# Will this change to a Trainium2 kernel pass its check?

The kernel runs 3 model parts in a row (internvit, dcn, santa) on the 8 cores of one Trainium2 chip. It is written with Tile and Bass and kept as a source tree under src/, which a build step joins into one file. The check builds it, runs it in the instruction-level simulator with the race detector on, and compares the outputs with a reference. The source before the change passes.

## The change

~~~diff
--- a/src/dcn/finish.py
+++ b/src/dcn/finish.py
@@ -49,10 +49,12 @@
         f.finish(t, p.y1, k.c.ident)
         f.finish(z, p.h2all, d.bn, d.bd3, k.stream.slot("d23"))
         keep(k, f, p, s.every1["A"], m)
-def run_rows(k, d, s, i, pair):
-    p = d.parts[i]
-    with k.flows.section("dcn_rows_" + p.name) as f:
-        if i == 1:
-            k.nc.scalar.preload_act_table_set(LOG_EXP)
-        f.finish(rows(k, f, d, p, [pair[:, b, :] for b in range(2)], s.every1[p.name]), pair, k.c.eps5)
+def run_others(k, d, s):
+    pp = k.arena.pp
+    with k.flows.section("dcn_rows") as f:
+        k.nc.scalar.preload_act_table_set(LOG_EXP)
+        c = rows(k, f, d, d.parts[2], [pp[3][:, 0, :]], s.every1["C"])
+        b = rows(k, f, d, d.parts[1], [pp[2][:, i, :] for i in range(2)], s.every1["B"])
+        f.finish(c, pp[3])
+        f.finish(b, pp[2], k.c.eps5)
 
--- a/src/internvit/enter.py
+++ b/src/internvit/enter.py
@@ -10,7 +10,6 @@
         k.stream.issue(f, "d1")
         turn, proj = Turn(k, f, v), Project(k, f, v)
         vbank = [pp[2][:, i, :].rearrange("p (b c) -> p b c", b=4) for i in range(2)]
-        proj.scale_weights()
         turn.block(2)
         turn.block(3)
         proj.lift()
@@ -61,7 +60,6 @@
         f.finish(proj.done[0, 1, 1], v.rsb)
         f.finish(proj.done["v", 1], v.rscol)
         f.finish(proj.const, v.head, v.tail, k.c.rest, k.c.turn)
-        f.finish(proj.scaled, v.gain, v.wraw)
         f.finish(turned, v.cols1, v.cols1b)
         f.finish(att.rowed, v.mneg, v.ws, v.pk1, k.c.ones, k.c.neg)
 
--- a/src/internvit/ln1.py
+++ b/src/internvit/ln1.py
@@ -18,11 +18,11 @@
     k.nc.scalar.preload_act_table_set(LOG_EXP)
     f.finish(k.late.load(f, f.act, k.sems.late), v.pk1)
     quarter(0)
-    k.spid = k.nc.sync.partition_id()
-    xl = f.load(f.sp, k.sems.own[0], v.xl[:], x[bass.ds(k.spid * P, P), :])
     weights = [f.load(f.sp, k.sems.w[b], v.wraw[:, b], ins[cfg.N + "w_" + n].rearrange("(p j) c -> p j c", p=P)) for b, n in enumerate("qkv")]
     for mark in weights:
         f.finish(mark, v.wraw)
+    k.spid = k.nc.sync.partition_id()
+    xl = f.load(f.sp, k.sems.own[0], v.xl[:], x[bass.ds(k.spid * P, P), :])
     for i in range(1, 4):
         quarter(i)
     pairs = x[0:384, :].rearrange("(n t) c -> t n c", t=2)
@@ -34,18 +34,23 @@
     with k.flows.section("vit_padding") as f:
         f.finish(f.dve.tick(k.nc.vector.memset(v.srall[:], 0.0)), v.srall)
         f.finish(f.dve.tick(k.nc.vector.memset(v.lift[:], 0.0)), v.lift)
-def statistics(k, v, between):
+def statistics(k, v, prepare):
     nc, c, pp = k.nc, k.c, k.arena.pp
     with k.flows.section("vit_statistics") as f:
         xl, e, weights = start_loads(k, f, v)
         fixed_parts(k, f, v)
         warm(k, pp[1][:, 0, :], 16)
+        turn = Turn(k, f, v)
+        f.pe.wait(v.loaded[0])
+        turn.block(0)
+        turn.block(1)
+        warm(k, pp[1][:, 0, :], 24)
         m = f.dve.tick(nc.vector.memset(v.bsel[:], 0.0))
         f.dve.wait(m, e)
         nc.vector.tensor_copy(v.gain[:], v.gb[:, 0, :])
-        m = f.dve.tick(nc.vector.tensor_copy(v.bsel[:, :, 3:6], v.gb[:, 1, :].unsqueeze(2).broadcast_to([P, cfg.KB, 3])))
-        f.finish(m, v.bsel, v.gain, v.gb, v.brow)
-        bsel = m
+        bsel = f.dve.tick(nc.vector.tensor_copy(v.bsel[:, :, 3:6], v.gb[:, 1, :].unsqueeze(2).broadcast_to([P, cfg.KB, 3])))
+        f.finish(bsel, v.bsel, v.gain, v.gb, v.brow)
+        prepare(f, bsel, *weights)
         f.dve.wait(statistics_of(k, f, v.st6, v.xl, 2, xl))
         m = aggregate(k, f, [v.mr[:, 0:2]], [v.st6[:]])
         f.act.wait(m)
@@ -58,12 +63,6 @@
         nc.vector.tensor_copy(v.t9[:, :, 2], v.mr[:])
         f.dve.wait(m)
         m = f.dve.tick(nc.vector.tensor_sub(v.t9[:, :, 1], v.mr[:], v.t9[:, :, 0]))
-        turn = Turn(k, f, v)
-        f.pe.wait(v.loaded[0])
-        turn.block(0)
-        turn.block(1)
-        warm(k, pp[1][:, 0, :], 24)
-        between(f, bsel, *weights)
         f.pe.wait(m)
         out = pp[2][0:ROWS, 0, 0:P]
         t = f.pe.tick(nc.tensor.matmul(out, v.t9[:].rearrange("p a b -> p (a b)"), c.ident[:], start=True, stop=True))
--- a/src/internvit/qkv.py
+++ b/src/internvit/qkv.py
@@ -1,16 +1,23 @@
 from src.internvit import config as cfg
 from src.internvit.ln1 import ROWS
 from src.common.pe import accumulate
-from src.common.types import ALU, P
+from src.common.types import ACT, ALU, P
 def lift_rows(k):
     return k.arena.pp[2][0:ROWS, 1, 0:384]
-def bias_rows(k, f, v, *ready):
+def prepare(k, f, v, bsel, *weights):
     nc, c, out = k.nc, k.c, lift_rows(k)
-    f.pe.wait(*ready)
+    f.pe.wait(bsel, *weights)
     for j in range(cfg.KB):
         nc.tensor.matmul(out, v.bsel[:, j, :], v.wraw[:, :, j, :], start=j == 0, stop=False)
     m = f.pe.tick(nc.tensor.matmul(out, c.pos[0:1, :], v.brow[0:1, :, :], start=False, stop=False))
     f.finish(m, v.wraw, v.bsel, v.brow, c.pos, k.arena.pp[2])
+    f.act.wait(bsel, *weights)
+    f.dve.wait(*weights)
+    for j in range(4):
+        a = nc.scalar.activation(v.ws[:, :, j, :], v.wraw[:, :, j, :], ACT.Identity, scale=v.gain[:, j : j + 1])
+        d = nc.vector.tensor_scalar(v.ws[:, :, 4 + j, :], v.wraw[:, :, 4 + j, :], v.gain[:, 4 + j : 5 + j], None, ALU.mult)
+    for m in (f.act.tick(a), f.dve.tick(d)):
+        f.finish(m, v.ws, v.wraw, v.gain)
 class Project:
     def __init__(self, k, f, v):
         self.k, self.f, self.v, self.done = k, f, v, {}
@@ -18,14 +25,8 @@
         self.halves = [rows[:, cfg.HALF * h : cfg.HALF * (h + 1)].rearrange("p (n t) -> p t n", t=2) for h in range(2)]
     def rows(self, half, b):
         return self.halves[half][:, b // 2, P * (b % 2) : P * (b % 2) + P]
-    def scale_weights(self):
-        f, v, nc = self.f, self.v, self.k.nc
-        for j in range(cfg.KB):
-            ins = nc.vector.tensor_scalar(v.ws[:, :, j, :], v.wraw[:, :, j, :], v.gain[:, j : j + 1], None, ALU.mult)
-        self.scaled = f.dve.tick(ins)
     def lift(self):
         f, v, nc, c, out = self.f, self.v, self.k.nc, self.k.c, lift_rows(self.k)
-        f.pe.wait(self.scaled)
         for j in range(cfg.KB):
             ins = nc.tensor.matmul(out, c.neg[:], v.ws[:, :, j, :], start=False, stop=j == cfg.KB - 1)
         m = f.pe.tick(ins)
@@ -48,7 +49,7 @@
     def heads(self, i, half, bank, xt, blocks=range(cfg.KB)):
         f, v, nc = self.f, self.v, self.k.nc
         s = slice(half * cfg.HALF, (half + 1) * cfg.HALF)
-        f.pe.wait(self.scaled, *xt)
+        f.pe.wait(*xt)
         for j in blocks:
             nc.tensor.matmul(bank, v.ws[:, i, j, :], v.xnT[:, j, s], start=j == 0, stop=False)
     def close(self, i, half, bank):
@@ -63,7 +64,7 @@
             self.done[i, half, h] = f.dve.tick(ins)
     def values(self, half, bank, xt, part):
         f, v, nc = self.f, self.v, self.k.nc
-        f.pe.wait(self.scaled, *xt, self.const)
+        f.pe.wait(*xt, self.const)
         for b in (2 * part, 2 * part + 1):
             p = half * 4 + b
             terms = [(v.xnT[:, j, p * P : (p + 1) * P], v.ws[:, 2, j, :]) for j in range(cfg.KB)]
--- a/src/santa/mlp.py
+++ b/src/santa/mlp.py
@@ -23,7 +23,7 @@
         f.pe.wait(c.summed)
         banks = [pp[i // 2][:, i % 2, :].rearrange("p (m q) -> p m q", m=2) for i in range(4)]
         hid = up(k, f, s, norm, banks, statistics, keep)
-        k.stream.issue(f, "sd3", norm.h[2])
+        k.stream.issue(f, "sd3", norm.h[6])
         blocks = s.yall[:].rearrange("p r m t -> p (r m) t")
         for i in range(2):
             m = f.dve.tick(nc.vector.tensor_copy(s.res[:, i : i + 1, :], blocks[:, bass.ds(k.pid + 8 * i, 1), :]))
--- a/src/schedule.py
+++ b/src/schedule.py
@@ -18,7 +18,7 @@
         internvit(k, line, v, m, d, s, att)
         tokens(k, line, m, d, s, dcn(k, line, m, d, s))
 def internvit(k, line, v, m, d, s, att):
-    ln1.statistics(k, v, lambda f, *ready: qkv.bias_rows(k, f, v, *ready))
+    ln1.statistics(k, v, lambda f, *ready: qkv.prepare(k, f, v, *ready))
     line.gather(v.srall[0 : ln1.ROWS], v.sr[0 : ln1.ROWS], "R p c -> S p R c")
     enter.run(k, v, att)
     enter.to_owners(line, v.mixa, v.gotA)
@@ -78,16 +78,15 @@
     vmlp.total_b(k, m)
     smlp.own_rows(k, s, m)
     line.to_first(own_rows(s, m, "B"))
-    finish.run_rows(k, d, s, 1, k.arena.pp[0])
-    line.to_first(rows(s, b))
-    for what in ("1A", "0A", "0B", "1B"):
+    for what in ("1A", "0A", "0B"):
         store(k, s, what)
     smlp.run_down(k, s)
     line.swap(s.got0, s.part0, "R p s t -> s p R t")
     line.swap(s.got1, s.part1, "R p s t -> s p R t")
-    finish.run_rows(k, d, s, 2, k.arena.pp[2])
-    line.to_first(rows(s, c))
-    store(k, s, "1C")
+    finish.run_others(k, d, s)
+    for p in (c, b):
+        line.to_first(rows(s, p))
+        store(k, s, "1" + p.name)
     for i in range(2):
         reduce(k, s, i)
         y2 = ((s.every2a[i], P, s.y2a[i]), (s.every2b[i], 64, s.y2b[i]))
~~~

## Review

The diff moves the weight scaling from enter.py into qkv.prepare, drops the waits on self.scaled, replaces finish.run_rows by finish.run_others, and reorders the loads. This look at src/schedule.py, the last file of the diff, asks in which order the sections run.

~~~text
$ cat -n src/schedule.py | sed -n '1,80p'
1	import concourse.bass as bass
2	from src.common.types import P
3	from src.dcn import cross0, cross1, finish, weights
4	from src.internvit import enter, half_b, ln1, qkv
5	from src.internvit import mlp as vmlp
6	from src.internvit.attend import Attend
7	from src.outputs import store
8	from src.santa import config as santa
9	from src.santa import mlp as smlp
10	from src.santa.down import reduce
11	from src.setup import arrivals, setup
12	def run(k):
13	    v, m, d, s = setup(k)
14	    pp, tiles = k.arena.pp, arrivals(v, m, d, s)
15	    att = Attend(k, v, (pp[0], pp[3]), [pp[2][:, i, :] for i in range(2)], [pp[1][:, i, :] for i in range(2)])
16	    ln1.padding(k, v)
17	    with k.x.line(len(tiles) + 1, [t[:] for t in tiles]) as line:
18	        internvit(k, line, v, m, d, s, att)
19	        tokens(k, line, m, d, s, dcn(k, line, m, d, s))
20	def internvit(k, line, v, m, d, s, att):
21	    ln1.statistics(k, v, lambda f, *ready: qkv.bias_rows(k, f, v, *ready))
22	    line.gather(v.srall[0 : ln1.ROWS], v.sr[0 : ln1.ROWS], "R p c -> S p R c")
23	    enter.run(k, v, att)
24	    enter.to_owners(line, v.mixa, v.gotA)
25	    half_b.run(k, v, m, att)
26	    enter.to_owners(line, v.mixb, v.gotB)
27	    line.to_sibling(m.hA[:, 1], m.hA[:, 0])
28	    vmlp.first(k, v, m, lambda f: weights.fold(k, f), lambda f: small_loads(k, f, d, s))
29	    line.to_sibling(m.hB[:, 1], m.hB[:, 0])
30	    line.to_sibling(m.gA[:], m.sA[:])
31	    vmlp.second_up(k, m)
32	    vmlp.total_a(k, m)
33	    for p in d.parts:
34	        line.gather(p.yT, getattr(m, "y0A" + p.name), "R p j q -> S p R j q")
35	    vmlp.used_up(k, d.flag)
36	    line.meet(d.flags, d.flag)
37	def dcn(k, line, m, d, s):
38	    a, b, c = d.parts
39	    x1 = lambda p: line.gather(p.x1all, p.x1h, "R p m c -> S p R m c")
40	    d2 = lambda p: line.swap(p.d2got, p.d2p, "R p s c -> s p R c")
41	    st = lambda p: line.gather(p.stall[0 : p.rows], p.st[0 : p.rows], "R p b c -> S p R b c")
42	    h2 = lambda p: line.gather(p.h2all, p.h2, "R p c -> S p R c")
43	    cross0.run(k, d)
44	    for send in (x1, d2):
45	        send(a)
46	    for p in (b, c):
47	        x1(p)
48	    cross1.run_a(k, d, m)
49	    for send in (h2, st):
50	        send(a)
51	    for p in (b, c):
52	        d2(p)
53	    finish.run_a(k, d, s)
54	    line.gather(s.st3all[0 : a.rows], d.st3[0 : a.rows], "R p b c -> S p R b c")
55	    line.gather(s.yall, d.y1T, "R p m t -> S p R m t")
56	    line.keep_count()
57	    others = cross1.others(k, d, m, s)
58	    line.to_first(rows(s, a), own_rows(s, m, "A"))
59	    line.to_sibling(m.gB[:], m.sB[:])
60	    h2(b)
61	    return others
62	def small_loads(k, f, d, s):
63	    b_down = k.ins[santa.N + "b_down"]
64	    own = [(s.bd[:, P * i : P * i + P], b_down[bass.ds(k.spid * P + 1024 * i, P)]) for i in range(2)]
65	    f.finish(weights.load_rows(k, f, d, *own), s.bd)
66	def rows(s, p):
67	    every = s.every1[p.name]
68	    return lambda r: every[0 : p.rows, r], p.y1[0 : p.rows], every
69	def own_rows(s, m, half):
70	    every = s.every0[half]
71	    return lambda r: every[:, r], getattr(m, "y0r" + half)[:], every
72	def tokens(k, line, m, d, s, others):
73	    a, b, c = d.parts
74	    smlp.run_up(k, s, *others)
75	    line.gather(c.h2all, c.h2, "R p c -> S p R c")
76	    for p in (b, c):
77	        line.gather(p.stall[0 : p.rows], p.st[0 : p.rows], "R p b c -> S p R b c")
78	    vmlp.total_b(k, m)
79	    smlp.own_rows(k, s, m)
80	    line.to_first(own_rows(s, m, "B"))
~~~

schedule.py runs statistics, gather, enter, half_b, and later tokens with own_rows just before run_rows for part B. prepare now runs inside statistics and scales with gain and wraw. This look at src/common/flow.py, where f.finish and f.load likely live, asks what wait and finish record.

~~~text
$ cat -n src/common/flow.py | sed -n '1,80p'
1	from contextlib import contextmanager
2	ENGINES = ("pe", "act", "dve", "pool", "sp")
3	SETS = 3
4	class Lane:
5	    def __init__(self, eng, sem, section):
6	        self.eng, self.sem, self.section, self.n, self.seen = eng, sem, section, 0, {}
7	    def tick(self, ins):
8	        ins.then_inc(self.sem, 1)
9	        self.n += 1
10	        return (self.sem, self.n, self.section)
11	    def wait(self, *marks):
12	        for mark in marks:
13	            if mark is not None and mark[2] == self.section and self.seen.get(id(mark[0]), 0) < mark[1]:
14	                self.seen[id(mark[0])] = mark[1]
15	                self.eng.wait_ge(mark[0], mark[1])
16	class Flow:
17	    def __init__(self, done, lanes, section):
18	        self.done, self.lanes, self.section, self.loads = done, lanes, section, {}
19	        for name, lane in lanes.items():
20	            setattr(self, name, lane)
21	    def load(self, lane, sem, out, in_):
22	        lane.eng.dma_start(out=out, in_=in_).then_inc(sem, 16)
23	        self.loads[sem] = self.loads.get(sem, 0) + 16
24	        return (sem, self.loads[sem], self.section)
25	    def finish(self, mark, *tensors):
26	        self.done.setdefault(mark[:2], []).extend(t[:] for t in tensors)
27	    def end(self, *tensors, lanes=ENGINES):
28	        for name in lanes:
29	            if self.lanes[name].n:
30	                self.finish((self.lanes[name].sem, self.lanes[name].n), *tensors)
31	class Flows:
32	    def __init__(self, tc):
33	        nc = tc.nc
34	        self.tc, self.count = tc, 0
35	        self.engines = dict(pe=nc.tensor, act=nc.scalar, dve=nc.vector, pool=nc.gpsimd, sp=nc.sync)
36	        self.sems = [{e: tc.alloc_semaphore(f"{e}{i}") for e in ENGINES} for i in range(SETS)]
37	    @contextmanager
38	    def section(self, name):
39	        sems = self.sems[self.count % SETS]
40	        self.count += 1
41	        done = {}
42	        flow = Flow(done, {e: Lane(self.engines[e], sems[e], self.count) for e in ENGINES}, self.count)
43	        with self.tc.tile_critical(name=name, done=done):
44	            yield flow
45	            for lane in flow.lanes.values():
46	                if lane.n:
47	                    done.setdefault((lane.sem, lane.n), [])
48	            for sem, n in flow.loads.items():
49	                done.setdefault((sem, n), [])
~~~

The diff deletes and adds lines throughout src/internvit/ln1.py. This look asks what the file holds, with the section header, start_loads and statistics before the change.

~~~text
$ cat -n src/internvit/ln1.py | sed -n '1,80p'
1	import concourse.bass as bass
2	from src.internvit import config as cfg
3	from src.common.norm import aggregate
4	from src.common.norm import statistics as statistics_of
5	from src.common.pe import warm
6	from src.common.types import ACT, LOG_EXP, P
7	ROWS = 9
8	DVE_COPIES = (3, 5)
9	def start_loads(k, f, v):
10	    ins, x, v.loaded = k.ins, k.ins[cfg.N + "x"], []
11	    def quarter(i):
12	        v.loaded.append(f.load(f.sp, k.sems.x[i], v.xs[i][:], x[256 * i : 256 * i + 256, :].rearrange("(p t) c -> p t c", t=2)))
13	        f.finish(v.loaded[i], v.xs[i])
14	    for i, n in enumerate(("g_a", "b_a")):
15	        f.load(f.act, k.sems.early, v.gb[:, i, :], ins[cfg.N + n].rearrange("(p j) -> p j", p=P))
16	    for b, n in enumerate("qkv"):
17	        e = f.load(f.act, k.sems.early, v.brow[0:1, b, :], ins[cfg.N + "b_" + n].rearrange("(o c) -> o c", o=1))
18	    k.nc.scalar.preload_act_table_set(LOG_EXP)
19	    f.finish(k.late.load(f, f.act, k.sems.late), v.pk1)
20	    quarter(0)
21	    k.spid = k.nc.sync.partition_id()
22	    xl = f.load(f.sp, k.sems.own[0], v.xl[:], x[bass.ds(k.spid * P, P), :])
23	    weights = [f.load(f.sp, k.sems.w[b], v.wraw[:, b], ins[cfg.N + "w_" + n].rearrange("(p j) c -> p j c", p=P)) for b, n in enumerate("qkv")]
24	    for mark in weights:
25	        f.finish(mark, v.wraw)
26	    for i in range(1, 4):
27	        quarter(i)
28	    pairs = x[0:384, :].rearrange("(n t) c -> t n c", t=2)
29	    for at, n, rows in ((0, 24, pairs[1]), (24, 24, pairs[0]), (48, 16, x[384:512, :]), (64, 64, x[512:1024, :])):
30	        own = f.load(f.sp, k.sems.own[1], v.xo[at : at + n, :], rows[bass.ds(k.spid * n, n), :])
31	    f.finish(own, v.xo)
32	    return xl, e, weights
33	def padding(k, v):
34	    with k.flows.section("vit_padding") as f:
35	        f.finish(f.dve.tick(k.nc.vector.memset(v.srall[:], 0.0)), v.srall)
36	        f.finish(f.dve.tick(k.nc.vector.memset(v.lift[:], 0.0)), v.lift)
37	def statistics(k, v, between):
38	    nc, c, pp = k.nc, k.c, k.arena.pp
39	    with k.flows.section("vit_statistics") as f:
40	        xl, e, weights = start_loads(k, f, v)
41	        fixed_parts(k, f, v)
42	        warm(k, pp[1][:, 0, :], 16)
43	        m = f.dve.tick(nc.vector.memset(v.bsel[:], 0.0))
44	        f.dve.wait(m, e)
45	        nc.vector.tensor_copy(v.gain[:], v.gb[:, 0, :])
46	        m = f.dve.tick(nc.vector.tensor_copy(v.bsel[:, :, 3:6], v.gb[:, 1, :].unsqueeze(2).broadcast_to([P, cfg.KB, 3])))
47	        f.finish(m, v.bsel, v.gain, v.gb, v.brow)
48	        bsel = m
49	        f.dve.wait(statistics_of(k, f, v.st6, v.xl, 2, xl))
50	        m = aggregate(k, f, [v.mr[:, 0:2]], [v.st6[:]])
51	        f.act.wait(m)
52	        m = f.act.tick(nc.scalar.activation(v.lnv[:], v.mr[:, 1:2], ACT.Ln, bias=c.eps6[:]))
53	        f.act.wait(m)
54	        nc.scalar.activation(v.mr[:, 1:2], v.lnv[:], ACT.Exp, scale=0.5)
55	        m = f.act.tick(nc.scalar.activation(v.mr[:, 2:3], v.lnv[:], ACT.Exp, scale=-0.5))
56	        f.dve.wait(m)
57	        m = f.dve.tick(nc.vector.tensor_copy(v.t9[:, :, 0], v.mr[:]))
58	        nc.vector.tensor_copy(v.t9[:, :, 2], v.mr[:])
59	        f.dve.wait(m)
60	        m = f.dve.tick(nc.vector.tensor_sub(v.t9[:, :, 1], v.mr[:], v.t9[:, :, 0]))
61	        turn = Turn(k, f, v)
62	        f.pe.wait(v.loaded[0])
63	        turn.block(0)
64	        turn.block(1)
65	        warm(k, pp[1][:, 0, :], 24)
66	        between(f, bsel, *weights)
67	        f.pe.wait(m)
68	        out = pp[2][0:ROWS, 0, 0:P]
69	        t = f.pe.tick(nc.tensor.matmul(out, v.t9[:].rearrange("p a b -> p (a b)"), c.ident[:], start=True, stop=True))
70	        f.dve.wait(t)
71	        m = f.dve.tick(nc.vector.tensor_copy(v.sr[0:ROWS, :], out))
72	        f.finish(m, v.sr, v.mr, v.t9, v.lnv, v.xl, v.st6, c.eps6, pp[2])
73	        f.finish(t, c.ident, c.ones, pp[1])
74	        for b, pair in ((0, pp[0]), (1, pp[3])):
75	            f.finish(turn.out[b], v.xnT, pair)
76	def fixed_parts(k, f, v):
77	    parts = ((v.va[:, 0, :, 64:128], 1.0, ()), (v.va[:, 1, :, 0:64], 1.0, (v.va,)), (v.mneg[:], 0.0, (v.mneg,)))
78	    parts += ((v.ka[64:128, :, :], 0.0, ()), (v.qa[64:128, :, :], 0.0, (v.qa,)), (v.ka[64:65, :, :], 1.0, (v.ka,)))
79	    for part, value, tensors in parts:
80	        m = f.pool.tick(k.nc.gpsimd.memset(part, value))
~~~

flow.py lines 11-15 show that a Lane waits only for marks passed to it, skips marks of another section, and has no same-engine wait of its own; ln1.py line 45 writes v.gain on nc.vector without a tick, and new prepare gives f.dve only the weights. This grep asks what the docs demand of two accesses on one engine.

~~~text
$ grep -rnE 'same.engine|in.order|pipelin|program order|RAW|read.after.write' docs
(library or docs, not printed)
~~~

schedule.py lines 20-25 show statistics before enter.run, with only line.gather between, so v.ws is now written one section earlier. This grep from the diff's names ws, wraw and gain asks where these tiles are placed and which lines of src/ read or write them.

~~~text
$ grep -rnE '\b(ws|wraw|gain|y1|every1)\b' src
src/outputs.py:20:            rows(to.rearrange("p (r c) -> p r c", r=8), s.every1[what[1]][0 : to.shape[0], :, b, :])
src/internvit/plan.py:9:    "wraw": ([3, 8, 128], BF16, 38912),
src/internvit/plan.py:10:    "ws": ([3, 8, 128], BF16, 45056),
src/internvit/plan.py:30:    "gain": ([8], F32, 74496),
src/internvit/enter.py:64:        f.finish(proj.scaled, v.gain, v.wraw)
src/internvit/enter.py:66:        f.finish(att.rowed, v.mneg, v.ws, v.pk1, k.c.ones, k.c.neg)
src/internvit/qkv.py:11:        nc.tensor.matmul(out, v.bsel[:, j, :], v.wraw[:, :, j, :], start=j == 0, stop=False)
src/internvit/qkv.py:13:    f.finish(m, v.wraw, v.bsel, v.brow, c.pos, k.arena.pp[2])
src/internvit/qkv.py:24:            ins = nc.vector.tensor_scalar(v.ws[:, :, j, :], v.wraw[:, :, j, :], v.gain[:, j : j + 1], None, ALU.mult)
src/internvit/qkv.py:30:            ins = nc.tensor.matmul(out, c.neg[:], v.ws[:, :, j, :], start=False, stop=j == cfg.KB - 1)
src/internvit/qkv.py:53:            nc.tensor.matmul(bank, v.ws[:, i, j, :], v.xnT[:, j, s], start=j == 0, stop=False)
src/internvit/qkv.py:69:            terms = [(v.xnT[:, j, p * P : (p + 1) * P], v.ws[:, 2, j, :]) for j in range(cfg.KB)]
src/internvit/ln1.py:23:    weights = [f.load(f.sp, k.sems.w[b], v.wraw[:, b], ins[cfg.N + "w_" + n].rearrange("(p j) c -> p j c", p=P)) for b, n in enumerate("qkv")]
src/internvit/ln1.py:25:        f.finish(mark, v.wraw)
src/internvit/ln1.py:45:        nc.vector.tensor_copy(v.gain[:], v.gb[:, 0, :])
src/internvit/ln1.py:47:        f.finish(m, v.bsel, v.gain, v.gb, v.brow)
src/schedule.py:67:    every = s.every1[p.name]
src/schedule.py:68:    return lambda r: every[0 : p.rows, r], p.y1[0 : p.rows], every
src/dcn/parts.py:1:NAMES = ("yT", "own", "x1", "x1h", "h1", "d2p", "x1all", "d2got", "x2", "xp", "st", "stall", "mv", "rs", "h2", "h2all", "y1")
src/dcn/plan.py:37:    **parts("y1", lambda n, b: [b, 256], BF16, 40960, 41984, 43008),
src/dcn/finish.py:19:    return f.dve.tick(k.nc.vector.scalar_tensor_tensor(p.y1[r, b, :], p.xp[r, b, :], p.rs[r, b : b + 1], out, ALU.mult, ALU.add)), z
src/dcn/finish.py:22:    m = f.dve.tick(k.nc.vector.tensor_copy(every[0 : p.rows, 0], p.y1[0 : p.rows]))
src/dcn/finish.py:23:    f.finish(m, every, p.y1)
src/dcn/finish.py:28:    f.finish(m, p.xp, p.stall, p.mv, p.rs, d.gn, p.y1)
src/dcn/finish.py:40:            t = f.pe.tick(turn(k, [bank[b][:, i, 0:96] for i in range(2)], blocks(p.y1[0:96, b, :], 2)))
src/dcn/finish.py:42:            sm = f.dve.tick(nc.vector.bn_stats(d.st3[0:96, b, :], p.y1[0:96, b, :]))
src/dcn/finish.py:48:        f.finish(sm, p.y1)
src/dcn/finish.py:49:        f.finish(t, p.y1, k.c.ident)
src/dcn/finish.py:51:        keep(k, f, p, s.every1["A"], m)
src/dcn/finish.py:57:        f.finish(rows(k, f, d, p, [pair[:, b, :] for b in range(2)], s.every1[p.name]), pair, k.c.eps5)
src/setup.py:28:    s.every0, s.every1 = ({p: getattr(s, n + p) for p in parts} for n, parts in (("every0", "AB"), ("every1", "ABC")))
src/setup.py:35:    return [v.srall, v.gotA, v.gotB, *(getattr(m, n + h) for n in "hg" for h in "AB"), d.flags, *parts, s.st3all, s.yall, *s.every0.values(), *s.every1.values(), s.got0, s.got1, *s.every2a, *s.every2b]
~~~

The docs page on the vector engine, near line 325 of 02-vector-engine.md, speaks of same-engine read after write without a semaphore. The grep in src also placed ws at 45056 and gain at 74496 in internvit/plan.py. This look asks what that page says of a small scalar operand and how many instructions between suffice.

~~~text
$ cat -n docs/trainium-docs/engines/02-vector-engine.md | sed -n '311,350p'
(library or docs, not printed)
~~~

The open point is whether the check's race detector orders two instructions of one engine by themselves. This grep in lib asks which file defines that rule.

~~~text
$ grep -rnE 'race.detect|detect_race|same.engine|happens.before|RaceDetector' lib/concourse
(library or docs, not printed)
~~~

The grep placed the vit tiles in src/internvit/plan.py. With v.ws written in statistics instead of in enter, this look asks which tiles share bytes 45056 to 51200, and so whether anything of statistics lies under v.ws.

~~~text
$ cat -n src/internvit/plan.py | sed -n '1,60p'
1	from src.common.types import BF16, F32
2	ENTER = {
3	    "xnT": ([8, 1024], BF16, 0),
4	    **{f"xs{i}": ([2, 1024], BF16, 16384 + 4096 * i) for i in range(4)},
5	    "rsb": ([2, 512], F32, 32768),
6	    "xl": ([1024], BF16, 36864),
7	    "pT": ([4, 512], BF16, 81920),
8	    "rc": ([512], F32, 86016),
9	    "wraw": ([3, 8, 128], BF16, 38912),
10	    "ws": ([3, 8, 128], BF16, 45056),
11	    "qa": ([2, 1024], BF16, 51200),
12	    "ka": ([2, 1024], BF16, 55296),
13	    "va": ([2, 8, 128], BF16, 59392),
14	    "srall": ([8, 128], BF16, 63488),
15	    "mixa": ([512], BF16, 63488),
16	    "mixb": ([512], BF16, 64512),
17	    "gotA": ([8, 64], BF16, 65536),
18	    "gotB": ([8, 64], BF16, 66560),
19	    "xo": ([1024], BF16, 67584),
20	    "xb": ([8, 128], F32, 69632),
21	    "lift": ([384], BF16, 69632),
22	    "head": ([384], BF16, 70400),
23	    "tail": ([384], F32, 71168),
24	    "sr": ([128], BF16, 72704),
25	    "bsel": ([8, 9], BF16, 72960),
26	    "rscol": ([8], F32, 73120),
27	    "lnv": ([1], F32, 73152),
28	    "t9": ([3, 3], BF16, 73184),
29	    "pk1": ([128], BF16, 73984),
30	    "gain": ([8], F32, 74496),
31	    "gb": ([2, 8], BF16, 74592),
32	    "cols1": ([64], F32, 74656),
33	    "cols1b": ([64], BF16, 74912),
34	    "brow": ([3, 128], BF16, 75168),
35	    "st6": ([2, 6], F32, 76000),
36	    "mr": ([3], F32, 76064),
37	    "mneg": ([2, 4, 72], BF16, 76512),
38	}
39	MLP = {
40	    "hA": ([2, 8, 64], BF16, 79872),
41	    "xhA": ([8, 64], BF16, 49152),
42	    "xhB": ([8, 64], BF16, 82944),
43	    "sqA": ([8, 64], BF16, 50176),
44	    "sqB": ([8, 64], BF16, 84992),
45	    "rsA": ([64], F32, 73728),
46	    "rsB": ([64], F32, 86272),
47	    "x2A": ([8, 64], F32, 40960),
48	    "cA": ([8, 64], F32, 43008),
49	    "x2B": ([8, 64], F32, 45056),
50	    "cB": ([8, 64], F32, 47104),
51	    "sA": ([8, 64], BF16, 49152),
52	    "sB": ([8, 64], BF16, 50176),
53	    "hid": ([16, 128], BF16, 51200),
54	    "y0AA": ([8, 24], BF16, 59392),
55	    "y0AB": ([8, 24], BF16, 59776),
56	    "y0AC": ([8, 16], BF16, 60160),
57	    "y0A": ([8, 64], BF16, 60416),
58	    "y0rA": ([512], BF16, 59392),
59	    "y0B": ([8, 64], BF16, 60416),
60	    "y0rB": ([512], BF16, 61440),
~~~

The grep listed y1 and every1 in src/dcn/finish.py, where run_others replaces run_rows with pp[3] for C and pp[2] for B. This look asks what rows waits for, returns, and how keep and finish use the banks, given that c is not finished on eps5.

~~~text
$ cat -n src/dcn/finish.py | sed -n '1,58p'
1	from src.common.norm import aggregate, inverse_root
2	from src.common.pe import accumulate, blocks, turn
3	from src.common.types import ALU, BF16, LOG_EXP, P
4	def normalize(k, f, d, p):
5	    nc, r = k.nc, slice(0, p.rows)
6	    xp, mv, rs = p.xp[r], p.mv[r], p.rs[r]
7	    m = aggregate(k, f, [mv[:, b, :] for b in range(p.blocks)], [p.stall[r, :, b, :] for b in range(p.blocks)])
8	    root = inverse_root(k, f, rs, mv[:, :, 1], k.c.eps5[r], m)
9	    f.dve.wait(m)
10	    for b in range(p.blocks):
11	        ins = nc.vector.scalar_tensor_tensor(xp[:, b, :], xp[:, b, :], mv[:, b, 0:1], d.gn[r], ALU.subtract, ALU.mult)
12	    return f.dve.tick(ins), root
13	def deep(k, f, d, p, b, bank, ready, *free):
14	    w3, out, r = k.stream.view("d23", 1), bank[0 : p.rows, 0:256], slice(0, p.rows)
15	    f.pe.wait(*free)
16	    biases = [(k.c.ident[:, r], t[:]) for t in (d.bn, d.bd3)]
17	    z = f.pe.tick(accumulate(k, out, biases + [(p.h2all[:, j, p.block(b)], w3[:, j, :]) for j in range(8)]))
18	    f.dve.wait(z, *ready)
19	    return f.dve.tick(k.nc.vector.scalar_tensor_tensor(p.y1[r, b, :], p.xp[r, b, :], p.rs[r, b : b + 1], out, ALU.mult, ALU.add)), z
20	def keep(k, f, p, every, made):
21	    f.dve.wait(made)
22	    m = f.dve.tick(k.nc.vector.tensor_copy(every[0 : p.rows, 0], p.y1[0 : p.rows]))
23	    f.finish(m, every, p.y1)
24	def rows(k, f, d, p, banks, every):
25	    ready = normalize(k, f, d, p)
26	    for b in range(p.blocks):
27	        m, z = deep(k, f, d, p, b, banks[b], ready)
28	    f.finish(m, p.xp, p.stall, p.mv, p.rs, d.gn, p.y1)
29	    f.finish(z, p.h2all, d.bn, d.bd3, k.c.ident, k.stream.slot("d23"))
30	    keep(k, f, p, every, m)
31	    return m
32	def run_a(k, d, s):
33	    nc, pp, p = k.nc, k.arena.pp, d.parts[0]
34	    with k.flows.section("dcn_tokens") as f:
35	        bank = [pp[0][:, i, 0:P].bitcast(BF16).rearrange("p (m q) -> p m q", m=2) for i in range(2)]
36	        ready = normalize(k, f, d, p)
37	        made = [deep(k, f, d, p, b, pp[2][:, b, :], ready) for b in range(2)]
38	        for b, (m, z) in enumerate(made):
39	            f.pe.wait(m)
40	            t = f.pe.tick(turn(k, [bank[b][:, i, 0:96] for i in range(2)], blocks(p.y1[0:96, b, :], 2)))
41	            f.dve.wait(m)
42	            sm = f.dve.tick(nc.vector.bn_stats(d.st3[0:96, b, :], p.y1[0:96, b, :]))
43	            f.act.wait(t)
44	            ym = f.act.tick(nc.scalar.copy(d.y1T[:, :, p.block(b)], bank[b][:, :, 0:96]))
45	        f.finish(sm, d.st3)
46	        f.finish(ym, d.y1T, pp[0])
47	        f.finish(m, pp[2], p.xp, p.stall, p.mv, p.rs, d.gn, k.c.eps5)
48	        f.finish(sm, p.y1)
49	        f.finish(t, p.y1, k.c.ident)
50	        f.finish(z, p.h2all, d.bn, d.bd3, k.stream.slot("d23"))
51	        keep(k, f, p, s.every1["A"], m)
52	def run_rows(k, d, s, i, pair):
53	    p = d.parts[i]
54	    with k.flows.section("dcn_rows_" + p.name) as f:
55	        if i == 1:
56	            k.nc.scalar.preload_act_table_set(LOG_EXP)
57	        f.finish(rows(k, f, d, p, [pair[:, b, :] for b in range(2)], s.every1[p.name]), pair, k.c.eps5)
~~~

The page reports, measured on trn2 in the default relaxed ordering mode, that a per-partition scalar from a tensor_reduce was read stale by the very next Vector operation with no semaphore between, and that a semaphore, one Vector operation between or the strict ordering setting each removed this; plan.py lines 3-37 put ws at 45056-51199, between wraw and qa, with no overlap in ENTER. This look at the page's next lines asks how the detector treats two unheld Vector instructions.

~~~text
$ cat -n docs/trainium-docs/engines/02-vector-engine.md | sed -n '350,400p'
(library or docs, not printed)
~~~

The lib grep pointed to race_detector.pyi as the stub of the detector. The gap is v.gain, copied on nc.vector at ln1.py line 45 and then read by nc.vector.tensor_scalar in prepare. This look at the stub asks what it states about order within one engine.

~~~text
$ cat -n lib/concourse/race_detector.pyi | sed -n '1,80p'
(library or docs, not printed)
~~~

finish.py lines 24-31 show rows issuing finish marks for each part and lines 52-57 one section each, so run_others joins the two in one section, C first, with pp[3] for C and pp[2] for B; the diff of schedule.py also moves the rows of B behind smlp.run_down and the swaps. The diff also moves the sd3 issue in src/santa/mlp.py from norm.h[2] to norm.h[6]. This look asks what the stream issue of sd3 takes there.

~~~text
$ cat -n src/santa/mlp.py | sed -n '1,60p'
1	import concourse.bass as bass
2	from src.dcn.rows import turn_own
3	from src.santa.down import down
4	from src.santa.up import Norm, spread, up
5	def run_up(k, s, b, c):
6	    pp, nc = k.arena.pp, k.nc
7	    with k.flows.section("santa_up") as f:
8	        def evacuate():
9	            b.within(f).evacuate()
10	            c.within(f).evacuate()
11	        def statistics():
12	            b.statistics()
13	            c.statistics()
14	        def keep():
15	            b.keep()
16	            c.keep()
17	        rows = spread(k, f, s, pp[2], evacuate)
18	        norm = Norm(k, f, s, rows, pp[2])
19	        c.total()
20	        c.hidden()
21	        b.turn()
22	        c.turn()
23	        f.pe.wait(c.summed)
24	        banks = [pp[i // 2][:, i % 2, :].rearrange("p (m q) -> p m q", m=2) for i in range(4)]
25	        hid = up(k, f, s, norm, banks, statistics, keep)
26	        k.stream.issue(f, "sd3", norm.h[2])
27	        blocks = s.yall[:].rearrange("p r m t -> p (r m) t")
28	        for i in range(2):
29	            m = f.dve.tick(nc.vector.tensor_copy(s.res[:, i : i + 1, :], blocks[:, bass.ds(k.pid + 8 * i, 1), :]))
30	        f.finish(m, s.res, s.yall)
31	        f.finish(c.kept, pp[3])
32	        f.finish(norm.last, pp[2], s.mv, s.st3all)
33	        f.finish(norm.h[15], s.tt, s.rs, k.c.eps5)
34	        f.finish(hid[-1], pp[0], pp[1], s.hid, k.tail.cols)
35	        f.end(s.h, k.c.identf, k.c.ident, *(k.stream.slot(f"su{j}") for j in range(4)), lanes=("pe",))
36	def own_rows(k, s, vm):
37	    with k.flows.section("vit_rows") as f:
38	        f.finish(turn_own(k, f, vm.y0B, vm.y0rB, s.every0["B"], k.arena.pp[2][:, 0, :]), k.arena.pp[2])
39	def run_down(k, s):
40	    pp = k.arena.pp
41	    with k.flows.section("santa_down") as f:
42	        banks = [pp[2 + i // 2][:, i % 2, :] for i in range(4)]
43	        z, last = down(k, f, s, banks)
44	        for m in last:
45	            f.finish(m, pp[2], pp[3])
46	        f.finish(z, s.hid, *(k.stream.slot(f"sd{j}") for j in range(4)))
~~~

mlp.py line 26 shows only that the stream issue of sd3 takes a norm.h mark, so that hazard stays open. The lines read of the vector page's next section and of the detector stub state no rule of the check on a read after a write within one engine, but the page at line 325 says that the DRAIN after a Vector operation does not make such a read safe. The verdict asks what the check reports for v.gain.

## Verdict

1. The change scales v.wraw into v.ws within vit_statistics, half on nc.scalar and half on nc.vector, joins the B and C rows, and moves loads and the sd3 issue.
2. v.gain is written at ln1.py line 45 by nc.vector without a tick; the following copy ticks as bsel. Before, the reads by nc.vector lay in the section of enter.py, after the marks of f.finish(m, ..., v.gain) at line 47, which Tile likely waited for.
3. Now prepare gives f.act both bsel and the weights, so the nc.scalar reads are ordered. f.dve gets the weights alone. Lane.wait (flow.py lines 11-15) adds no other wait, and m, e at line 44 precede the write. No semaphore therefore orders the nc.vector write of v.gain before the tensor_scalar scale reads. The stale reads that the vector page reports were by the very next operation, and one operation between removed them; here the copy into v.bsel stands between, but the detector likely wants the semaphore, as the waits at ln1.py lines 44 and 59 suggest.
4. v.ws at 45056-51199 overlaps no other ENTER tile (plan.py lines 3-37); enter's PE reads lost self.scaled and rely on the section marks for v.ws, likely enough.
5. run_others uses pp[3] for C and pp[2] for B, with marks from rows (finish.py lines 24-31); the helpers' scratch was not read: open, weighed low.
6. sd3 after norm.h[6] instead of norm.h[2]: stream.issue was not read: open, weighed low.
7. Step 3 weighs most: data race on v.gain.

Forecast: data race.

## The check

~~~text
tile_stack_internvit_dcn_santa.py: 37 modules, 1672 lines
E   concourse.bass_interp.WorkerRaceCondition: Worker process crashed during simulation: 1 (exit code 1), 2 (exit code 1), 3 (exit code 1), 4 (exit code 1), 5 (exit code 1), 6 (exit code 1), 7 (exit code 1), 8 (exit code 1)
E   Worker 1 raised bass_rust.RaceCondition: Single-core race (core 0)
E   READ(timed_kernel/vit_gain_179) without proper synchronization with prior op WRITE(timed_kernel/vit_gain_179) which is DVE instruction #16, but this READ is only synchronized with DVE instructions through #15.
E   Prior Instruction I-414 : DVE TensorCopy wait:S[early]>=80 out=[dt.float32@timed_kernel/vit_gain_179_set:[[8, 128], [1, 8]]] in=[dt.bfloat16@timed_kernel/vit_gb_180_set:[[16, 128], [1, 8]]]  layer=timed_kernel
E   Current Instruction I-437 : DVE TensorScalarPtr wait:S[w2]>=16 out=[dt.bfloat16@timed_kernel/vit_ws_159_set+512:[[3072, 128], [1024, 3], [1, 128]]] in=[dt.bfloat16@timed_kernel/vit_wraw_158_set+512:[[3072, 128], [1024, 3], [1, 128]], dt.float32@timed_kernel/vit_gain_179_set+4:[[8, 128], [1, 1]]] op0=AluOpType.mult reverse0=False op1=AluOpType.bypass reverse1=False apply_transpose=False is_tensor_scalar_addr=False is_scalar_tensor_tensor=False is_tensor_tensor_scan=False negate_second_output=False  layer=timed_kernel
E   Prior WRITE AP: PhysicalAccessPattern(ap=[[8, 128], [1, 8]], offset=0, dtype=dt.float32, dynamic_ap_info=None, memref='timed_kernel/vit_gain_179', memsetref='timed_kernel/vit_gain_179_set', shape_register=None, bass_ap=None)
E   Current READ AP: PhysicalAccessPattern(ap=[[8, 128], [1, 1]], offset=4, dtype=dt.float32, dynamic_ap_info=None, memref='timed_kernel/vit_gain_179', memsetref='timed_kernel/vit_gain_179_set', shape_register=None, bass_ap=None)
E   Shadow view of prior WRITE:48
E   Shadow view of current READ:52
E   Prior Instruction Traceback:
E     File "test_sim_stack_internvit_dcn_santa.py", line 1161, in test_tile_stack_internvit_dcn_santa
E       _rtest()
E     File "test_sim_stack_internvit_dcn_santa.py", line 867, in test_tile_stack_internvit_dcn_santa
E       _ret = tile_stack_internvit_dcn_santa_kernel(tc, ins, outs)
E     File "src/main.py:23, in tile_stack_internvit_dcn_santa_kernel
E       schedule__run(k)
E     File "src/schedule.py:18, in schedule__run
E       schedule__internvit(k, line, v, m, d, s, att)
E     File "src/schedule.py:21, in schedule__internvit
E       internvit_ln1__statistics(k, v, lambda f, *ready: internvit_qkv__prepare(k, f, v, *ready))
E     File "src/internvit/ln1.py:50, in internvit_ln1__statistics
E       nc.vector.tensor_copy(v.gain[:], v.gb[:, 0, :])
E   Current Instruction Traceback:
E     File "test_sim_stack_internvit_dcn_santa.py", line 1161, in test_tile_stack_internvit_dcn_santa
E       _rtest()
E     File "test_sim_stack_internvit_dcn_santa.py", line 867, in test_tile_stack_internvit_dcn_santa
E       _ret = tile_stack_internvit_dcn_santa_kernel(tc, ins, outs)
E     File "src/main.py:23, in tile_stack_internvit_dcn_santa_kernel
E       schedule__run(k)
E     File "src/schedule.py:18, in schedule__run
E       schedule__internvit(k, line, v, m, d, s, att)
E     File "src/schedule.py:21, in schedule__internvit
E       internvit_ln1__statistics(k, v, lambda f, *ready: internvit_qkv__prepare(k, f, v, *ready))
E     File "src/internvit/ln1.py:53, in internvit_ln1__statistics
E       prepare(f, bsel, *weights)
E     File "src/schedule.py:21, in <lambda>
E       internvit_ln1__statistics(k, v, lambda f, *ready: internvit_qkv__prepare(k, f, v, *ready))
E     File "src/internvit/qkv.py:18, in internvit_qkv__prepare
E       d = nc.vector.tensor_scalar(v.ws[:, :, 4 + j, :], v.wraw[:, :, 4 + j, :], v.gain[:, 4 + j : 5 + j], None, common_types__ALU.mult)
E   caused by RuntimeError: in instruction I-437: OpDebugInfo(OpDebugInfoData { op_name: None, tensorizer_id: None, filename: Some("tile_stack_internvit_dcn_santa.py"), lineno: Some(1285), bass_funcname: Some("internvit_qkv__prepare"), kernel_name: Some("test_tile_stack_internvit_dcn_santa:timed_kernel"), 
E   (The other workers' errors are in this exception's `raised`, and on stderr.)
1 failed
~~~

## Finding the cause

The check answered the question of v.gain: it reports a single-core race on vit_gain_179 between the TensorCopy at ln1.py line 50 and the TensorScalarPtr at qkv.py line 18. This run asks whether a wait of f.dve for bsel clears that race and whether another fault stands behind it.

The message names vit_gain_179: I-437, the nc.vector.tensor_scalar at src/internvit/qkv.py line 18, reads v.gain, while it is synchronized with DVE instructions through #15 and the write is #16. That write is I-414, the nc.vector.tensor_copy into v.gain at src/internvit/ln1.py line 50. It carries no tick; the next copy, into v.bsel, ticks as bsel, so a wait for bsel covers both. Inside prepare the change gives bsel to f.act.wait, but f.dve.wait(*weights) leaves it out, and I-437 shows a wait on the weight semaphore w2. The scaling was formerly in the section of enter.py; the change moved it into the section that writes v.gain, so that no section boundary separates write and read. The line that set it off is f.dve.wait(*weights) in qkv.py.

~~~diff
--- a/src/internvit/qkv.py
+++ b/src/internvit/qkv.py
@@ -12,7 +12,7 @@
     m = f.pe.tick(nc.tensor.matmul(out, c.pos[0:1, :], v.brow[0:1, :, :], start=False, stop=False))
     f.finish(m, v.wraw, v.bsel, v.brow, c.pos, k.arena.pp[2])
     f.act.wait(bsel, *weights)
-    f.dve.wait(*weights)
+    f.dve.wait(bsel, *weights)
     for j in range(4):
         a = nc.scalar.activation(v.ws[:, :, j, :], v.wraw[:, :, j, :], ACT.Identity, scale=v.gain[:, j : j + 1])
         d = nc.vector.tensor_scalar(v.ws[:, :, 4 + j, :], v.wraw[:, :, 4 + j, :], v.gain[:, 4 + j : 5 + j], None, ALU.mult)
~~~

The wait for bsel orders the write of v.gain before the nc.vector reads, so the race on vit_gain_179 should go away. The check likely passes; the scratch of the joined rows section and the sd3 issue after norm.h[6] were not read to the end, so a second fault there remains possible.

~~~text
tile_stack_internvit_dcn_santa.py: 37 modules, 1672 lines
Relative error of output 0 in the simulator: 2.665e-03
Relative error of output 1 in the simulator: 4.486e-03
Relative error of output 2 in the simulator: 5.110e-03
1 passed
~~~

## Why

In the changed kernel nc.vector writes v.gain without a tick at src/internvit/ln1.py line 50; its next copy, into v.bsel, ticks as bsel. In the same section, nc.vector.tensor_scalar at src/internvit/qkv.py line 18 reads v.gain after f.dve.wait(*weights), which leaves bsel out. A section is a tile_critical body (flow.py line 43), where by docs/trainium-docs/programming-models/02-tile.md Tile adds no waits between instructions, even within one engine. The check reported a RaceCondition on vit_gain_179: write #16, read synchronized through #15. Adding bsel to that wait was the only edit, and the check passed.

Carry away: the nc.vector reads of v.gain failed in the section of its write with waits for the weights alone, and held with a wait for bsel, ticked after the write, or, in the earlier source, in a later section.

Read before the verdict: src/schedule.py:1-80, src/common/flow.py:1-80, src/internvit/ln1.py:1-80, docs/trainium-docs/engines/02-vector-engine.md:311-350, src/internvit/plan.py:1-60, src/dcn/finish.py:1-58, docs/trainium-docs/engines/02-vector-engine.md:350-400, lib/concourse/race_detector.pyi:1-80, src/santa/mlp.py:1-60.
